# Will this change to a Trainium2 kernel pass its check?

The kernel runs 3 model parts in a row (pe, gru, lumina) on the 8 cores of one Trainium2 chip. It is written with Tile and Bass and kept as a source tree under src/, which a build step joins into one file. The check builds it, runs it in the instruction-level simulator with the race detector on, and compares the outputs with a reference. The source before the change passes.

## The change

~~~diff
--- a/src/common/banks.py
+++ b/src/common/banks.py
@@ -10,7 +10,7 @@
     ("max_first", (1, 2, 3, 4), "att", "att", ("max",)),
     ("score", (3, 4, 5), "att", "att", ("max_first",)),
     ("out", (6, 7), "att", "att", ()),
-    ("mod", (5,), "att", "att", ("score",)),
+    ("mod", (5, 7), "att", "att", ("score", "out")),
     ("own", (1, 2), "att", "att", ("max", "max_first")),
     ("wo0", (0,), "att", "att", ("max",)),
     ("norm0", (1, 2), "att", "att", ("max", "max_first", "own")),
--- a/src/lumina/mod.py
+++ b/src/lumina/mod.py
@@ -1,7 +1,8 @@
 from src.common import banks, vectors
 from src.common.names import ACT, P
 from src.lumina.config import GAIN_A, GAIN_M, KC, SHIFT_A, SHIFT_M
-BANK = banks.of("mod")
+BANKS = banks.of("mod")
+THIRD = 384
 def vector(k, which, c=0, count=1):
     at = KC * which + c
     return k.sb.l_mod[:, :, :].rearrange("p r j -> p (r j)")[:, at : at + count]
@@ -14,21 +15,27 @@
     k.pool.chain(nc.gpsimd.tensor_mul(sb.l_c0[:, :], sb.l_th[:, :], cond))
     k.pool.chain(nc.gpsimd.tensor_add(sb.l_c0[:, :], sb.l_c0[:, :], cond))
     return k.pool.mark(nc.gpsimd.tensor_scalar_mul(sb.l_silu[:, :], sb.l_c0[:, :], 0.5))
-def chunk(k, j, silu):
-    nc, sb = k.nc, k.sb
+def rows(k, silu, part):
+    nc, sb, n = k.nc, k.sb, THIRD
     k.pe.after(k.pool, silu)
     for i in range(3):
         k.stream.wait(k.pe, f"l_mod{i}")
+    ps = sb.bank(BANKS[part % 2])[:, 0:n]
     for c in range(KC):
-        inst = nc.tensor.matmul(sb.bank(BANK)[:, j : j + 1], lhsT=sb.l_w_mod[:, c, j * P : (j + 1) * P], rhs=sb.l_silu[:, c : c + 1], start=(c == 0), stop=(c == KC - 1))
-    return inst
-def columns(k, silu, blocks):
-    for j in blocks:
-        inst = chunk(k, j, silu)
+        j, lhs = c % 4, sb.l_silu[:, c : c + 1].broadcast_to([P, 32])
+        rhs = sb.l_w_mod[:, c, part * n : (part + 1) * n]
+        inst = nc.tensor.matmul(ps[32 * j : 32 * j + 32], lhsT=lhs, rhs=rhs, start=c < 4, stop=c >= KC - 4, skip_group_check=True)
+    k.act.after(k.pe, k.pe.mark(inst))
+    return k.act.mark(nc.scalar.copy(sb.l_mrow[:, part * n : (part + 1) * n], ps))
+def columns(k, mark):
+    nc, sb = k.nc, k.sb
+    k.pe.after(k.act, mark)
+    for j in range(9):
+        inst = nc.tensor.matmul(sb.bank(BANKS[1])[:, j : j + 1], lhsT=sb.l_mrow[:, j * P : (j + 1) * P], rhs=sb.k_32th[:, :], start=True, stop=True)
     return k.pe.mark(inst)
 def keep(k, mark):
     k.dve.after(k.pe, mark)
-    return k.dve.mark(k.nc.vector.tensor_add(k.sb.l_modown[:, :], k.sb.bank(BANK)[:, 0:9], vectors.col(k, "lumina_b_mod", 0, 9)))
+    return k.dve.mark(k.nc.vector.tensor_add(k.sb.l_modown[:, :], k.sb.bank(BANKS[1])[:, 0:9], vectors.col(k, "lumina_b_mod", 0, 9)))
 def send(k, read, past):
     for line, m in (*past, (k.dve, read)):
         k.pool.after(line, m)
--- a/src/lumina/plan.py
+++ b/src/lumina/plan.py
@@ -11,6 +11,7 @@
     ("l_w_up", W0 + 59904, (P, 12, 512), BF, "gru", "l_ff"),
     ("l_w_down", W0 + 72192, (P, 4, 1536), BF, "gru", "l_down"),
     ("l_silu", 3264, (P, 12), BF, "start", "wo"),
+    ("l_mrow", A0 + 52736, (P, 1152), BF, "att", "att"),
     ("l_modown", 3296, (P, 9), F32, "start", "gru"),
     ("l_mod", 3360, (P, 8, 9), F32, "start", "end"),
     ("l_g1", 3648, (P, 12), F32, "start", "end"),
--- a/src/pe/first.py
+++ b/src/pe/first.py
@@ -1,5 +1,4 @@
 from src.common import banks, rope, vectors
-from src.common.warm import warm
 from src.lumina import mod
 from src.pe import attention, norm, project
 from src.pe.config import CHUNKS, TILES, by_block
@@ -28,18 +27,19 @@
     def turn(self, t):
         norm.turn(self.k, self.n, t, banks.of("tile"), project.BANK_SPARE, IDLE.get(t, 0))
     def bias(self):
-        project.fold_bias(self.k, self.fold, self.loads.qkv, self.loads.early)
+        for load in (self.loads.qkv, self.loads.early):
+            load.done(self.k.pe)
+        project.fold_bias(self.k, self.fold)
+    def columns(self):
+        project.fold_columns(self.k, self.fold)
     def gain(self):
-        project.fold_gain(self.k, self.fold, self.loads.early)
-    def more_gain(self):
-        project.fold_more(self.k, self.fold)
+        project.fold_gain(self.k, self.fold, self.loads.qkv, self.loads.early)
     def ready(self, i):
-        self.k.pe.after(self.k.act, self.fold.bias)
         self.k.pe.after(self.k.act, self.n.copied[min(4 * i + 3, TILES - 1)])
         for pair in self.fold.scaled:
             self.k.pe.after(*pair)
     def product(self, i, which):
-        project.product(self.k, self.p, i, CHUNKS[i], which)
+        project.product(self.k, self.p, i, CHUNKS[i], which, self.fold)
     def value_product(self, i, *tiles):
         self.marks[i] = project.value_product(self.k, self.p, i, CHUNKS[i], tiles)
     def values(self, i):
@@ -74,17 +74,16 @@
     f.stats(3)
     f.scale(2)
     f.turn(2)
+    f.scale(3)
+    f.turn(3)
+    f.gain()
+    f.bias()
     f.stats(4)
-    f.bias()
-    f.scale(3)
-    f.gain()
-    f.turn(3)
-    f.more_gain()
     f.spread(0, 0, 1, 2, 3)
+    f.columns()
     f.stats(5)
     f.scale(4)
     f.stats(6)
-    warm(k, project.BANK_SPARE, 6)
     f.ready(0)
     f.product(0, 1)
     f.turn(4)
--- a/src/pe/layer.py
+++ b/src/pe/layer.py
@@ -39,7 +39,7 @@
         k.pool.after(k.dve, projected.turns[2, 0].raw)
         k.sp.after(k.pool, k.pool.mark(nc.gpsimd.memset(sb.pe_xo[:, 1], 0.0)))
         load.own_rows(k, loads.own)
-        k.stream.each(down, 3, 2)
+        k.stream.each(down, 3, 2, [(k.pe, k.mod)])
     projected.late[2] = load_behind_projections
     def after_maxes():
         own.append(output.Own(k, loads.own, s.wide.read[s.wide.count - 1]))
@@ -47,15 +47,17 @@
         own.append(t)
         products = [lambda m=m: t.products(range(m, m + 2), free) for m in range(0, 8, 2)]
         return [*own[0].calls(), *products, lambda: t.residual(own[0].mark)]
-    def columns(*blocks):
-        k.mod = mod.columns(k, projected.silu, blocks)
-    for i in range(5):
-        projected.beside[i] = lambda i=i: columns(*range(2 * i, min(2 * i + 2, 9)))
-    projected.beside[5] = lambda: read.append(mod.keep(k, k.mod))
+    def columns():
+        k.mod = mod.columns(k, rows[-1])
+        read.append(mod.keep(k, k.mod))
+    rows = []
+    for i in range(3):
+        projected.beside[i] = lambda i=i: rows.append(mod.rows(k, projected.silu, i))
+    projected.beside[4] = columns
     attention.run(k, projected, s, after_maxes, read)
     (own, first_tokens), read = own, read[0]
     k.x.off(k.sp, "mix2")
-    k.stream.each(down_last, 2, 8, [(k.pe, k.mod)])
+    k.stream.each(down_last, 2, 8)
     h2, parts = output.run(k, s, own.mark, first_tokens, lambda i, ready: mlp.first_part(k, i, ready), lambda mark, cols: mlp.move_residual(k, mark, cols))
     mod.send(k, read, [h2])
     act = mlp.up(k, h2, parts)
--- a/src/pe/plan.py
+++ b/src/pe/plan.py
@@ -5,16 +5,17 @@
 DN_COLS = 6 * P
 ROWS = (
     ("w_qkv", W_QKV, (P, 3, 8, P), BF, "start", "qkv"),
+    ("w_qkvg", W_DN + 27648, (P, 3, 8, P), BF, "start", "qkv"),
     ("w_o", W_O, (P, 8, 1024), BF, "start", "wo"),
     ("w_up", W_UP, (P, 8, 8, 512), BF, "start", "up"),
     ("w_dn_last", W_DN, (P, 32, 2 * P), BF, "att", "l_wo"),
     ("w_dn", W_DN + 16384, (P, 32, DN_COLS), BF, "att", "down"),
     ("pe_x", X_TILES, (P, 10, 1024), BF, "start", "qkv"),
     ("pe_hT", A0, (P, 8, 1280), BF, "start", "qkv"),
-    ("pe_hn", W_DN + 32768, (P, 4, 1024), BF, "start", "qkv"),
+    ("pe_hn", W_DN + 33792, (P, 4, 1024), BF, "start", "qkv"),
     ("pe_qb", A0 + 20736, (P, 2, 2, 512), BF, "start", "qkv"),
     ("pe_t1", A0 + 26624, (P, 2, 512), BF, "start", "qkv"),
-    ("pe_t2", W_DN + 40960, (P, 2, 512), BF, "start", "qkv"),
+    ("pe_t2", W_DN + 41984, (P, 2, 512), BF, "start", "qkv"),
     ("pe_cvb", A0 + 28672, (P, P), F32, "start", "qkv"),
     ("pe_qa", A0 + 29184, (P, 2, 1280), BF, "start", "att"),
     ("pe_ka", A0 + 34304, (P, 2, 1280), BF, "start", "att"),
@@ -24,7 +25,7 @@
     ("pe_mixall", A0 + 49664, (P, 8, 160), BF, "start", "wo"),
     ("v_bqkv", A0 + 53504, (1, 3, P), BF, "start", "qkv"),
     ("pe_angn", A0 + 52224, (P, 2, 10, 32), BF, "start", "qkv"),
-    ("pe_angx", W_DN + 43008, (P, 8, 2, 32, 2), BF, "start", "qkv"),
+    ("pe_angx", A0 + 42080, (P, 8, 2, 32, 2), BF, "start", "qkv"),
     ("pe_PT0", A0, (P, 10, 512), BF, "att", "att"),
     ("pe_PT1", A0 + 10240, (P, 10, 512), BF, "att", "att"),
     ("pe_m2", A0 + 20480, (P, 2, 4, 2), F32, "att", "att"),
--- a/src/pe/project.py
+++ b/src/pe/project.py
@@ -2,14 +2,12 @@
 from src.common.names import ACT, ALU, P
 from src.pe.config import KC
 BANK_Q, BANK_K, BANKS_TURN, BANK_V, BANK_SPARE = (banks.of(n) for n in ("q", "k", "pair", "v", "spare"))
-BY_ACT, BY_DVE = range(2), (range(2, 4), range(4, KC))
+BY_DVE, BY_POOL = range(5), range(5, KC)
 class Fold:
-    scaled, bias = [], 0
-def fold_bias(k, f, weights, early):
+    scaled, bias, cqk = [], 0, 0
+def fold_bias(k, f):
     nc, sb = k.nc, k.sb
-    weights.done(k.pe)
-    early.done(k.pe)
-    ps, pv = sb.bank(BANK_Q), sb.bank(BANK_K)[:, 0:P]
+    ps, pv = sb.bank(BANKS_TURN[0]), sb.bank(BANKS_TURN[1])[:, 0:P]
     for i in range(2):
         for c in range(KC):
             nc.tensor.matmul(ps[:, i : i + 1], lhsT=sb.w_qkv[:, i, c], rhs=sb.v_ba[:, c : c + 1], start=(c == 0), stop=False)
@@ -20,33 +18,32 @@
     f.v = k.pe.mark(nc.tensor.matmul(pv, lhsT=sb.k_ones[0:1, :], rhs=sb.v_bqkv[:, 2], start=False, stop=True))
     k.act.after(k.pe, f.v)
     f.bias = k.act.mark(nc.scalar.copy(sb.pe_cvb[:, :], pv))
-def fold_gain(k, f, early):
+def fold_columns(k, f):
+    k.dve.after(k.pe, f.qk)
+    f.cqk = k.dve.mark(k.nc.vector.tensor_copy(k.sb.v_cqk[:, :], k.sb.bank(BANKS_TURN[0])[:, 0:2]))
+def fold_gain(k, f, weights, early):
     nc, sb = k.nc, k.sb
     early.done(k.dve)
     gains = k.dve.chain(nc.vector.tensor_copy(sb.v_gaf[:, :], sb.v_ga[:, :]))
-    k.act.after(k.dve, gains)
-    for c in BY_ACT:
-        inst = nc.scalar.activation(out=sb.w_qkv[:, :, c], in_=sb.w_qkv[:, :, c], func=ACT.Copy, scale=sb.v_gaf[:, c : c + 1])
-    f.scaled = [(k.act, k.act.mark(inst))]
-    k.dve.after(k.pe, f.v)
-    nc.vector.tensor_copy(sb.v_cqk[:, :], sb.bank(BANK_Q)[:, 0:2])
-    fold_more(k, f, BY_DVE[0])
-def fold_more(k, f, chunks=BY_DVE[1]):
-    for c in chunks:
-        inst = k.nc.vector.tensor_scalar_mul(k.sb.w_qkv[:, :, c], k.sb.w_qkv[:, :, c], k.sb.v_gaf[:, c : c + 1])
-    f.scaled.append((k.dve, k.dve.mark(inst)))
+    for line, engine, chunks in ((k.dve, nc.vector, BY_DVE), (k.pool, nc.gpsimd, BY_POOL)):
+        weights.done(line)
+        line.after(k.dve, gains)
+        for c in chunks:
+            inst = engine.tensor_scalar_mul(sb.w_qkvg[:, :, c], sb.w_qkv[:, :, c], sb.v_gaf[:, c : c + 1])
+        f.scaled.append((line, line.mark(inst)))
 class Chunks:
     def __init__(self):
         self.raw, self.angled, self.turns, self.values = {}, {}, {}, {}
-def product(k, s, i, chunk, which):
+def product(k, s, i, chunk, which, f):
     nc, sb = k.nc, k.sb
     _, _, t0, n, _, _ = chunk
     ps = sb.bank((BANK_Q, BANK_K)[which])[:, 0:n]
     k.pe.after(k.act, s.raw.get((i - 1, which)))
     for c in range(KC):
-        inst = nc.tensor.matmul(ps, lhsT=sb.w_qkv[:, which, c], rhs=sb.pe_hT[:, c, t0 : t0 + n], start=(c == 0), stop=(c == KC - 1))
+        inst = nc.tensor.matmul(ps, lhsT=sb.w_qkvg[:, which, c], rhs=sb.pe_hT[:, c, t0 : t0 + n], start=(c == 0), stop=(c == KC - 1))
     k.act.after(k.pe, k.pe.mark(inst))
     k.act.after(k.dve, s.angled.get((i - 2, which)))
+    k.act.after(k.dve, f.cqk)
     s.raw[i, which] = k.act.mark(nc.scalar.activation(out=sb.pe_qb[:, i % 2, which, 0:n], in_=ps, func=ACT.Identity, bias=sb.v_cqk[:, which : which + 1], scale=1.0))
 def value_product(k, s, i, chunk, tiles):
     nc, sb = k.nc, k.sb
@@ -56,7 +53,7 @@
     for t in tiles:
         for c in range(KC):
             at = t0 + t * P
-            inst = nc.tensor.matmul(ps[:, t * P : (t + 1) * P], lhsT=sb.pe_hT[:, c, at : at + P], rhs=sb.w_qkv[:, 2, c], start=(c == 0), stop=(c == KC - 1))
+            inst = nc.tensor.matmul(ps[:, t * P : (t + 1) * P], lhsT=sb.pe_hT[:, c, at : at + P], rhs=sb.w_qkvg[:, 2, c], start=(c == 0), stop=(c == KC - 1))
     return k.pe.mark(inst)
 def angled(k, s, i, chunk, tables, which):
     sb = k.sb
~~~

## Review

The change moves tiles, banks and waits. Which tiles does src/pe/plan.py place, at which offsets and until which stage?

~~~text
$ cat -n src/pe/plan.py | sed -n '1,52p'
1	from src.common.names import BF, F32, P
2	from src.pe.config import FIRST
3	W_QKV, W_O, W_UP, W_DN, A0 = 4096, 10240, 26624, 92160, 157696
4	X_TILES = W_DN + 45056
5	DN_COLS = 6 * P
6	ROWS = (
7	    ("w_qkv", W_QKV, (P, 3, 8, P), BF, "start", "qkv"),
8	    ("w_o", W_O, (P, 8, 1024), BF, "start", "wo"),
9	    ("w_up", W_UP, (P, 8, 8, 512), BF, "start", "up"),
10	    ("w_dn_last", W_DN, (P, 32, 2 * P), BF, "att", "l_wo"),
11	    ("w_dn", W_DN + 16384, (P, 32, DN_COLS), BF, "att", "down"),
12	    ("pe_x", X_TILES, (P, 10, 1024), BF, "start", "qkv"),
13	    ("pe_hT", A0, (P, 8, 1280), BF, "start", "qkv"),
14	    ("pe_hn", W_DN + 32768, (P, 4, 1024), BF, "start", "qkv"),
15	    ("pe_qb", A0 + 20736, (P, 2, 2, 512), BF, "start", "qkv"),
16	    ("pe_t1", A0 + 26624, (P, 2, 512), BF, "start", "qkv"),
17	    ("pe_t2", W_DN + 40960, (P, 2, 512), BF, "start", "qkv"),
18	    ("pe_cvb", A0 + 28672, (P, P), F32, "start", "qkv"),
19	    ("pe_qa", A0 + 29184, (P, 2, 1280), BF, "start", "att"),
20	    ("pe_ka", A0 + 34304, (P, 2, 1280), BF, "start", "att"),
21	    ("pe_va", A0 + 39424, (P, 10, 2, 66), BF, "start", "att"),
22	    ("pe_cosT", A0 + 44544, (P, 1280), BF, "start", "qkv"),
23	    ("pe_sinT", A0 + 47104, (P, 1280), BF, "start", "qkv"),
24	    ("pe_mixall", A0 + 49664, (P, 8, 160), BF, "start", "wo"),
25	    ("v_bqkv", A0 + 53504, (1, 3, P), BF, "start", "qkv"),
26	    ("pe_angn", A0 + 52224, (P, 2, 10, 32), BF, "start", "qkv"),
27	    ("pe_angx", W_DN + 43008, (P, 8, 2, 32, 2), BF, "start", "qkv"),
28	    ("pe_PT0", A0, (P, 10, 512), BF, "att", "att"),
29	    ("pe_PT1", A0 + 10240, (P, 10, 512), BF, "att", "att"),
30	    ("pe_m2", A0 + 20480, (P, 2, 4, 2), F32, "att", "att"),
31	    ("pe_m1", A0 + 20608, (P, 2, 4), BF, "att", "att"),
32	    ("pe_mixt", A0 + 20672, (P, 4, P), BF, "att", "att"),
33	    ("pe_rl", A0 + 21696, (P, 2, 4), F32, "att", "att"),
34	    ("pe_mix", A0 + 24768, (P, 8, 160), BF, "att", "wo"),
35	    ("pe_xo", A0 + 44544, (P, 2, 1024), BF, "att", "att"),
36	    ("pe_x2e", W_QKV, (P, 8, 160), F32, "att", "up"),
37	    ("pe_x2", A0, (P, 8, 160), F32, "up", "l_wo"),
38	    ("pe_c0", A0 + 21728, (P, 8, FIRST), F32, "att", "wo"),
39	    ("pe_x2b0", A0 + 27328, (P, 8, FIRST), BF, "att", "att"),
40	    ("pe_sq0", A0 + 42080, (P, 8, FIRST), BF, "att", "wo"),
41	    ("pe_h2a", A0 + 43104, (P, 8, FIRST), BF, "att", "wo"),
42	    ("pe_rs0", A0 + 52224, (P, 2, FIRST), F32, "att", "wo"),
43	    ("pe_x2b", A0 + 5120, (P, 8, 96), BF, "wo", "wo"),
44	    ("pe_c", A0 + 7680, (P, 8, 64), F32, "wo", "wo"),
45	    ("pe_cb", A0 + 11776, (P, 8, 32), F32, "wo", "wo"),
46	    ("pe_sq", A0 + 12800, (P, 8, 96), BF, "wo", "wo"),
47	    ("pe_h2", A0 + 15360, (P, 8, 96), BF, "wo", "up"),
48	    ("pe_rstd", A0 + 17920, (P, 2, 96), F32, "wo", "wo"),
49	    ("pe_hid", A0 + 29184, (P, 32, 160), BF, "wo", "l_wo"),
50	    ("pe_y0", A0 + 19200, (P, 8, 160), BF, "down", "l_wo"),
51	    ("pe_y0n", A0 + 21760, (P, 2, 1024), BF, "down", "l_wo"),
52	)
~~~

Which banks does each stage own in src/common/banks.py and what checks that table?

~~~text
$ cat -n src/common/banks.py | sed -n '1,71p'
1	from src.common.stages import STAGES
2	ROWS = (
3	    ("tile", (0, 1), "start", "qkv", ()),
4	    ("q", (2,), "start", "qkv", ()),
5	    ("k", (3,), "start", "qkv", ()),
6	    ("pair", (4, 5), "start", "qkv", ()),
7	    ("v", (6,), "start", "qkv", ()),
8	    ("spare", (7,), "start", "qkv", ()),
9	    ("max", (0, 1, 2), "att", "att", ()),
10	    ("max_first", (1, 2, 3, 4), "att", "att", ("max",)),
11	    ("score", (3, 4, 5), "att", "att", ("max_first",)),
12	    ("out", (6, 7), "att", "att", ()),
13	    ("mod", (5,), "att", "att", ("score",)),
14	    ("own", (1, 2), "att", "att", ("max", "max_first")),
15	    ("wo0", (0,), "att", "att", ("max",)),
16	    ("norm0", (1, 2), "att", "att", ("max", "max_first", "own")),
17	    ("wo1", (0,), "wo", "wo", ()),
18	    ("norm1", (1, 2), "wo", "wo", ()),
19	    ("up0", (3, 4, 0, 1), "wo", "up", ("wo1", "norm1")),
20	    ("wo2", (5,), "wo", "wo", ()),
21	    ("norm2", (6, 7), "wo", "wo", ()),
22	    ("up", (2, 5, 6, 7), "up", "up", ()),
23	    ("down", (0, 1, 2, 3), "down", "down", ()),
24	    ("rows0", (4, 7), "gru_out", "gru_out", ()),
25	    ("gate_rx", (0, 1), "gru", "gru", ()),
26	    ("gate_z", (2, 3), "gru", "gru", ()),
27	    ("gate_h", (4,), "gru", "gru", ()),
28	    ("state", (5, 6), "down", "gru", ()),
29	    ("warm_gru", (7,), "gru", "gru", ()),
30	    ("shift", (7, 3), "gru", "gru", ("gate_z", "warm_gru")),
31	    ("angles", (1,), "gru", "gru", ("gate_rx",)),
32	    ("late", (1, 3), "gru", "gru_out", ("gate_rx", "gate_z", "shift", "angles")),
33	    ("norm_x", (0, 2), "gru_out", "l_in", ()),
34	    ("rows1_late", (5,), "gru_out", "l_in", ()),
35	    ("down_last", (5,), "l_in", "l_qkv", ("rows1_late",)),
36	    ("warm_in", (3,), "l_in", "l_in", ()),
37	    ("pack", (0, 1, 2), "l_qkv", "l_qkv", ()),
38	    ("mean", (3, 4), "l_qkv", "l_qkv", ()),
39	    ("l_v", (6, 7), "l_qkv", "l_qkv", ()),
40	    ("l_score", (0, 1, 2), "l_att", "l_att", ()),
41	    ("l_max", (3, 4, 6), "l_att", "l_att", ()),
42	    ("l_out", (3, 4, 5), "l_att", "l_att", ("l_max",)),
43	    ("l_row", (7, 2), "l_att", "l_att", ("l_score",)),
44	    ("warm_att", (7,), "l_att", "l_att", ("l_row",)),
45	    ("early", (7,), "l_att", "l_att", ("l_row", "warm_att")),
46	    ("part", (0, 1, 2, 6), "l_wo", "l_wo", ()),
47	    ("sum", (7, 0), "l_wo", "l_wo", ("part",)),
48	    ("rows1_early", (2,), "l_wo", "l_wo", ("part",)),
49	    ("l_norm", (3, 4), "l_wo", "l_wo", ()),
50	    ("warm_wo2", (5,), "l_wo", "l_wo", ()),
51	    ("down_late", (5,), "l_wo", "l_wo", ("warm_wo2",)),
52	    ("shift2", (6,), "l_wo", "l_wo", ("part",)),
53	    ("rows0_late", (6,), "l_wo", "l_wo", ("part", "shift2")),
54	    ("gate", (0, 2), "l_ff", "l_ff", ()),
55	    ("gated", (1, 6), "l_ff", "l_ff", ()),
56	    ("part2", (3, 4, 5, 7), "l_down", "l_down", ()),
57	    ("sum2", (0, 6), "l_down", "l_down", ()),
58	    ("rows2", (1, 2, 3, 4), "l_down", "l_down", ("part2",)),
59	)
60	def checked(rows):
61	    stage, table = STAGES.index, {}
62	    for i, (name, banks, first, last, _) in enumerate(rows):
63	        for other, others, a, b, _ in rows[:i]:
64	            meet = stage(first) <= stage(b) and stage(a) <= stage(last) and set(banks) & set(others)
65	            assert not meet or other in rows[i][4], (other, name)
66	        table[name] = banks
67	    return table
68	TABLE = checked(ROWS)
69	def of(name):
70	    banks = TABLE[name]
71	    return banks[0] if len(banks) == 1 else banks
~~~

In which order does src/pe/layer.py emit the loads, the projections and the columns of mod?

~~~text
$ cat -n src/pe/layer.py | sed -n '1,72p'
1	from src.common import consts, tables, vectors
2	from src.common.lines import Batch
3	from src.gru import layer as gru_layer
4	from src.lumina import layer as lumina_layer
5	from src.lumina import load as lumina_load
6	from src.lumina import mod
7	from src.pe import attention, first, load, mlp, output
8	from src.pe.config import TILES
9	class Loads:
10	    def __init__(self, k):
11	        tc = k.tc
12	        self.early, self.late, self.consts, self.qkv = (Batch(tc, n) for n in ("early", "late", "consts", "qkv"))
13	        self.angles, self.own = Batch(tc, "angles"), Batch(tc, "own")
14	        self.x = [Batch(tc, f"x{t}") for t in range(TILES)]
15	def start(k):
16	    loads = Loads(k)
17	    load.x_and_weights(k, loads.x, loads.qkv, lambda: vectors.load_early(k, loads.early))
18	    consts.load(k, loads.consts)
19	    tables.use(k, tables.GATES)
20	    load.angles(k, loads.angles)
21	    k.pid = k.nc.partition_id()
22	    for key, out, in_ in lumina_load.mod_weights(k):
23	        k.stream.push(key, out, in_)
24	    vectors.load_late(k, loads.late)
25	    return loads
26	def run(k):
27	    nc, sb = k.nc, k.sb
28	    loads = start(k)
29	    loads.x[TILES - 1].done(k.sp)
30	    down, down_last = load.down_weights(k)
31	    for key, out, in_ in (*load.output_weights(k), *load.up_weights(k)):
32	        k.stream.push(key, out, in_)
33	    projected, s = first.run(k, loads)
34	    own, read = [], []
35	    def load_behind_projections():
36	        k.sp.after(k.pe, projected.last)
37	        k.sp.after(k.pe, projected.turns[2, 0].turned)
38	        k.sp.after(k.dve, projected.turns[2, 0].raw)
39	        k.pool.after(k.dve, projected.turns[2, 0].raw)
40	        k.sp.after(k.pool, k.pool.mark(nc.gpsimd.memset(sb.pe_xo[:, 1], 0.0)))
41	        load.own_rows(k, loads.own)
42	        k.stream.each(down, 3, 2)
43	    projected.late[2] = load_behind_projections
44	    def after_maxes():
45	        own.append(output.Own(k, loads.own, s.wide.read[s.wide.count - 1]))
46	        t, free = output.Tokens(k, 0, k.dve), [s.narrow.read[s.narrow.count - 1]]
47	        own.append(t)
48	        products = [lambda m=m: t.products(range(m, m + 2), free) for m in range(0, 8, 2)]
49	        return [*own[0].calls(), *products, lambda: t.residual(own[0].mark)]
50	    def columns(*blocks):
51	        k.mod = mod.columns(k, projected.silu, blocks)
52	    for i in range(5):
53	        projected.beside[i] = lambda i=i: columns(*range(2 * i, min(2 * i + 2, 9)))
54	    projected.beside[5] = lambda: read.append(mod.keep(k, k.mod))
55	    attention.run(k, projected, s, after_maxes, read)
56	    (own, first_tokens), read = own, read[0]
57	    k.x.off(k.sp, "mix2")
58	    k.stream.each(down_last, 2, 8, [(k.pe, k.mod)])
59	    h2, parts = output.run(k, s, own.mark, first_tokens, lambda i, ready: mlp.first_part(k, i, ready), lambda mark, cols: mlp.move_residual(k, mark, cols))
60	    mod.send(k, read, [h2])
61	    act = mlp.up(k, h2, parts)
62	    tables.use(k, tables.GATES)
63	    for line in (k.act, k.dve):
64	        k.x.departed(line, k.x.so_far())
65	        k.x.off(line, "mix2")
66	    gru_layer.prefetch(k, lumina_load.projection_weights(k))
67	    lumina_layer.prefetch_early(k)
68	    k.gains = mod.gains(k)
69	    entry = gru_layer.Entry(k, gru_layer.small_loads(k, [(k.pe, k.up_done[0])]))
70	    angles = lumina_layer.Angles(k)
71	    y = mlp.down(k, act, entry.chunk)
72	    return y, entry, angles
~~~

pe_hn, pe_t2 and w_qkvg stack from W_DN + 27648 up to 44032, below pe_x, but w_qkvg lies inside w_dn; l_mrow (A0 + 52736, 2304 bytes) covers part of pe_angn and v_bqkv; pe_angx meets pe_sq0 and pe_h2a; banks 5 and 7 now meet score and out. What does run in src/pe/first.py emit after line 80?

~~~text
$ cat -n src/pe/first.py | sed -n '80,153p'
80	    f.gain()
81	    f.turn(3)
82	    f.more_gain()
83	    f.spread(0, 0, 1, 2, 3)
84	    f.stats(5)
85	    f.scale(4)
86	    f.stats(6)
87	    warm(k, project.BANK_SPARE, 6)
88	    f.ready(0)
89	    f.product(0, 1)
90	    f.turn(4)
91	    f.product(0, 0)
92	    f.scale(5)
93	    f.turn(5)
94	    f.table(0)
95	    f.stats(7)
96	    f.spread(1, 0, 1)
97	    f.scale(6)
98	    f.turn(6)
99	    f.value_product(0, 0, 1)
100	    f.stats(8)
101	    f.spread(1, 2, 3)
102	    f.scale(7)
103	    f.turn(7)
104	    f.value_product(0, 2, 3)
105	    f.angled(0, 1)
106	    f.angled(0, 0)
107	    f.stats(9)
108	    f.scale(8)
109	    f.summed(0, 1)
110	    f.summed(0, 0, k.dve)
111	    f.table(1)
112	    f.spread(2, 0, 1, 2, 3)
113	    f.blank(6, 7, 8)
114	    f.ready(1)
115	    f.product(1, 1)
116	    f.turn(8)
117	    f.scale(9)
118	    f.turn(9)
119	    f.angled(1, 1)
120	    f.product(1, 0)
121	    s = attention.begin(k, f.p, f.n)
122	    s.early(k, 2)
123	    f.summed(1, 1)
124	    f.table(2)
125	    f.ready(2)
126	    f.product(2, 1)
127	    f.angled(1, 0)
128	    s.early(k, 2)
129	    f.values(0)
130	    f.summed(1, 0)
131	    f.product(2, 0)
132	    f.angled(2, 1)
133	    s.early(k, 1)
134	    f.vectors()
135	    f.summed(2, 1)
136	    s.early(k, 1)
137	    f.value_product(1, 0, 1)
138	    s.early(k, 2)
139	    f.value_product(1, 2, 3)
140	    f.values(1)
141	    p = f.p
142	    k.norms, p.tables = f.n, f.tables[2]
143	    def value_product():
144	        f.value_product(2, 0, 1)
145	        p.last = f.marks[2]
146	    def queries():
147	        f.angled(2, 0)
148	        k.pe.after(k.pool, k.cols)
149	        f.summed(2, 0, bank=project.BANK_SPARE)
150	    none = lambda: None
151	    p.beside = [*(none,) * 6, value_product]
152	    p.late = {0: queries, 1: lambda: f.values(2)}
153	    return p, s
~~~

Which banks of score and out does the attention code use?

~~~text
$ cat -n src/pe/attention.py | sed -n '1,80p'
1	from collections import defaultdict
2	from src.common import banks, softmax, tables
3	from src.common.names import AXIS, P
4	from src.pe.config import CHUNKS, SCALE, TILES
5	PIECES = ((0, 512), (512, 768))
6	BANKS_NARROW, BANKS_WIDE, BANKS_FIRST = banks.of("max")[:1], banks.of("max")[1:2], banks.of("max_first")[::2]
7	BANKS_SCORE, BANKS_OUT, BANKS_EARLY = banks.of("score"), banks.of("out"), banks.of("tile")
8	JOBS = [(j, h) for j in range(len(CHUNKS)) for h in range(2)]
9	LAST = len(CHUNKS) - 1
10	EACH = 65
11	WAIT, SPARE = 2, 11
12	EARLY = 2
13	DIVIDE, TURN = 1, 2
14	class State:
15	    def __init__(self, k):
16	        self.narrow, self.wide, self.wide_first = (softmax.Pass(slots) for slots in (BANKS_NARROW, BANKS_WIDE, BANKS_FIRST))
17	        self.score_ring, self.early_ring = softmax.Pass(BANKS_SCORE), softmax.Pass(BANKS_EARLY)
18	        self.rows, self.scored, self.weighed, self.divided, self.turned, self.kept = {}, {}, {}, {}, {}, {}
19	        self.first, self.maxes, row = [], [], None
20	        for i, job in enumerate(JOBS):
21	            first, second, finish = max_units(k, self, job, i < EARLY)
22	            self.first += first if i < EARLY else []
23	            units = second if i < EARLY else [unit for pair in zip(first, second) for unit in pair]
24	            self.maxes += [*units[:2], *([row] if row else []), *units[2:]]
25	            row = finish
26	        self.maxes += [lambda: None, row]
27	    def early(self, k, count):
28	        for _ in range(count):
29	            self.first.pop(0)()
30	def max_units(k, s, job, early):
31	    sb, nc = k.sb, k.nc
32	    j, h = job
33	    _, _, t0, n, _, _ = CHUNKS[j]
34	    tiles = n // P
35	    m, marks = sb.pe_m1[:, h, 0:tiles], []
36	    def unit(t, i):
37	        k0, width = PIECES[i]
38	        ring = ((s.early_ring if early else s.narrow), (s.wide if s.score_ring.count else s.wide_first))[i]
39	        softmax.max_unit(k, ring, sb.pe_qa[:, h, t0 + t * P : t0 + (t + 1) * P], sb.pe_ka[:, h], k0, width, sb.pe_m2[:, h, t, i : i + 1])
40	        if (t, i) == (tiles - 1, 1):
41	            k.dve.after(*ring.read[ring.count - 1])
42	            marks.append(k.dve.mark(nc.vector.reduce_max(out=m, in_=sb.pe_m2[:, h, 0:tiles], axis=AXIS.X)))
43	    def finish():
44	        s.rows[job] = k.act, softmax.max_rows(k, m, marks[0], tiles, s.narrow, sb.pe_qa[64:65, h, t0 : t0 + n], k.act)
45	    return [lambda t=t: unit(t, 0) for t in range(tiles)], [lambda t=t: unit(t, 1) for t in range(tiles)], finish
46	def units_of(job):
47	    tiles = 512 // CHUNKS[job[0]][3]
48	    return [(job, t, tiles) for t in range(0, TILES, tiles)]
49	def score(k, s, job, t, tiles):
50	    sb, (j, h) = k.sb, job
51	    _, _, t0, n, _, _ = CHUNKS[j]
52	    probs = (sb.pe_PT0, sb.pe_PT1)[h]
53	    if t == 0:
54	        k.pe.after(*s.rows[job])
55	    free = (k.pe, s.weighed.get((j - 1, h, t + tiles - 1)))
56	    keys = [sb.pe_ka[:, h, u * P : (u + 1) * P] for u in range(t, t + tiles)]
57	    s.scored[job, t] = softmax.score_unit(k, s.score_ring, sb.pe_qa[:, h, t0 : t0 + n], keys, n, SCALE, probs[:, t : t + tiles, 0:n], free)
58	def outputs(k, job):
59	    tiles = CHUNKS[job[0]][3] // P
60	    return k.sb.bank(BANKS_OUT[job[1]])[:, 0 : tiles * EACH].rearrange("p (t e) -> p t e", e=EACH)
61	def value(k, s, job, t, tiles):
62	    sb, (j, h) = k.sb, job
63	    n = CHUNKS[j][3]
64	    probs, out = (sb.pe_PT0, sb.pe_PT1)[h], outputs(k, job)
65	    if t == 0:
66	        k.pe.after(k.dve, s.divided.get((j - 1, h)))
67	        for pair in s.kept.get(j - 1, ()) if h == 1 else ():
68	            k.pe.after(*pair)
69	    for u in range(t, t + tiles):
70	        inst = softmax.weigh_unit(k, out, sb.pe_va[:, u, h, 0:EACH], probs[:, u, 0:n], s.scored[job, t], u == 0, u == TILES - 1)
71	    s.weighed[j, h, t + tiles - 1] = k.pe.mark(inst)
72	def divide(k, s, job):
73	    sb, (j, h) = k.sb, job
74	    out = outputs(k, job)
75	    tiles = out.shape[1]
76	    rec = sb.pe_rl[:, h, 0:tiles]
77	    k.dve.after(k.pe, s.weighed[j, h, TILES - 1])
78	    k.dve.after(k.pe, s.turned.get(j - 1))
79	    k.dve.chain(k.nc.vector.reciprocal(rec, out[:, :, 64]))
80	    wide = rec.unsqueeze(2).broadcast_to([P, tiles, 64])
~~~

The read of src/pe/attention.py lines 1-80 left open how far the late half of attention keeps its banks. What follows in src/pe/attention.py after line 80, and where are beside and late called?

~~~text
$ cat -n src/pe/attention.py | sed -n '80,148p'
80	    wide = rec.unsqueeze(2).broadcast_to([P, tiles, 64])
81	    s.divided[job] = k.dve.mark(k.nc.vector.tensor_mul(sb.pe_mixt[:, 0:tiles, 64 * h : 64 * h + 64], out[:, :, 0:64], wide))
82	def turn(k, s, j):
83	    sb, tiles = k.sb, CHUNKS[j][3] // P
84	    k.pe.after(k.dve, s.divided[j, 1])
85	    for t in range(tiles):
86	        inst = k.nc.tensor.transpose(turned(k, j, t), sb.pe_mixt[:, t], sb.k_ident[:, :])
87	    s.turned[j] = k.pe.mark(inst)
88	def turned(k, j, t):
89	    bank, at = (BANKS_OUT[1 - t], 0) if j == LAST else (BANKS_OUT[1], t)
90	    return k.sb.bank_bf(bank)[:, at * P : (at + 1) * P]
91	def keep(k, s, j):
92	    sb, nc, (_, _, _, n, each, own) = k.sb, k.nc, CHUNKS[j]
93	    s.kept[j] = []
94	    parts = ((0, 1, k.act, nc.scalar.copy), (1, 1, k.dve, nc.vector.tensor_copy)) if j == LAST else ((0, n // P, k.dve, nc.vector.tensor_copy),)
95	    for t, tiles, line, copy in parts:
96	        owners = P // each
97	        src = k.sb.bank_bf(BANKS_OUT[1 - t])[:, 0 : tiles * P].rearrange("p (c w) -> p c w", w=each)
98	        line.after(k.pe, s.turned[j])
99	        s.kept[j].append((line, line.mark(copy(sb.pe_mix[:, owners * t : owners * (t + tiles), own : own + each], src))))
100	    for pair in s.kept[j]:
101	        k.pool.after(*pair)
102	    k.x.scatter(f"mix{j}", sb.pe_mixall[:, :, own : own + each], sb.pe_mix[:, :, own : own + each], apart=j == LAST)
103	def begin(k, p, n):
104	    for which in range(2):
105	        p.turns[0, which].hold(k.pe)
106	    k.pe.after(k.pool, p.blank)
107	    k.pe.after(k.act, n.copied[TILES - 1])
108	    return State(k)
109	def run(k, p, s, after_maxes, read):
110	    for i in (1, 2):
111	        p.turns[i, 1].hold(k.pe)
112	    for which in range(2):
113	        k.pe.after(k.act, p.raw[2, which])
114	    k.pe.after(*s.early_ring.read[s.early_ring.count - 1])
115	    tables.use(k, tables.ATTENTION)
116	    maxes = s.maxes
117	    units = [unit for job in JOBS for unit in units_of(job)]
118	    later, last = defaultdict(list), []
119	    for call in p.beside:
120	        maxes.pop(0)()
121	        call()
122	    k.pe.after(*s.wide_first.read[s.wide_first.count - 1])
123	    k.pe.after(k.dve, read[0])
124	    beside = len(maxes)
125	    for i in range(len(units) + 2 + TURN):
126	        for call in later[i]:
127	            call()
128	        if i < len(units):
129	            score(k, s, *units[i])
130	        if i in p.late:
131	            p.late[i]()
132	        while maxes and len(maxes) > beside - (i + 1 - WAIT) * beside / (len(units) - SPARE - WAIT):
133	            maxes.pop(0)()
134	            if not maxes:
135	                last = after_maxes()
136	        if last:
137	            last.pop(0)()
138	        if 2 <= i < len(units) + 2:
139	            job, t, tiles = units[i - 2]
140	            k.pe.after(k.dve, p.values[2])
141	            value(k, s, job, t, tiles)
142	            if t + tiles == TILES:
143	                later[i + DIVIDE].append(lambda job=job: divide(k, s, job))
144	                if job[1] == 1:
145	                    later[i + TURN] += [lambda j=job[0]: turn(k, s, j), lambda j=job[0]: keep(k, s, j)]
146	    for call in last:
147	        call()
148	    return s
~~~

The diff gives the new fold code only in part. How do summed and the rest of src/pe/project.py up to line 80 use the pair, k and q banks, and which waits stand there?

~~~text
$ cat -n src/pe/project.py | sed -n '1,80p'
1	from src.common import banks, rope
2	from src.common.names import ACT, ALU, P
3	from src.pe.config import KC
4	BANK_Q, BANK_K, BANKS_TURN, BANK_V, BANK_SPARE = (banks.of(n) for n in ("q", "k", "pair", "v", "spare"))
5	BY_ACT, BY_DVE = range(2), (range(2, 4), range(4, KC))
6	class Fold:
7	    scaled, bias = [], 0
8	def fold_bias(k, f, weights, early):
9	    nc, sb = k.nc, k.sb
10	    weights.done(k.pe)
11	    early.done(k.pe)
12	    ps, pv = sb.bank(BANK_Q), sb.bank(BANK_K)[:, 0:P]
13	    for i in range(2):
14	        for c in range(KC):
15	            nc.tensor.matmul(ps[:, i : i + 1], lhsT=sb.w_qkv[:, i, c], rhs=sb.v_ba[:, c : c + 1], start=(c == 0), stop=False)
16	        inst = nc.tensor.matmul(ps[:, i : i + 1], lhsT=sb.v_bqkv[:, i], rhs=sb.k_ones[0:1, 0:1], start=False, stop=True)
17	    f.qk = k.pe.mark(inst)
18	    for c in range(KC):
19	        nc.tensor.matmul(pv, lhsT=sb.v_ba[:, c : c + 1].broadcast_to([P, P]), rhs=sb.w_qkv[:, 2, c], start=(c == 0), stop=False)
20	    f.v = k.pe.mark(nc.tensor.matmul(pv, lhsT=sb.k_ones[0:1, :], rhs=sb.v_bqkv[:, 2], start=False, stop=True))
21	    k.act.after(k.pe, f.v)
22	    f.bias = k.act.mark(nc.scalar.copy(sb.pe_cvb[:, :], pv))
23	def fold_gain(k, f, early):
24	    nc, sb = k.nc, k.sb
25	    early.done(k.dve)
26	    gains = k.dve.chain(nc.vector.tensor_copy(sb.v_gaf[:, :], sb.v_ga[:, :]))
27	    k.act.after(k.dve, gains)
28	    for c in BY_ACT:
29	        inst = nc.scalar.activation(out=sb.w_qkv[:, :, c], in_=sb.w_qkv[:, :, c], func=ACT.Copy, scale=sb.v_gaf[:, c : c + 1])
30	    f.scaled = [(k.act, k.act.mark(inst))]
31	    k.dve.after(k.pe, f.v)
32	    nc.vector.tensor_copy(sb.v_cqk[:, :], sb.bank(BANK_Q)[:, 0:2])
33	    fold_more(k, f, BY_DVE[0])
34	def fold_more(k, f, chunks=BY_DVE[1]):
35	    for c in chunks:
36	        inst = k.nc.vector.tensor_scalar_mul(k.sb.w_qkv[:, :, c], k.sb.w_qkv[:, :, c], k.sb.v_gaf[:, c : c + 1])
37	    f.scaled.append((k.dve, k.dve.mark(inst)))
38	class Chunks:
39	    def __init__(self):
40	        self.raw, self.angled, self.turns, self.values = {}, {}, {}, {}
41	def product(k, s, i, chunk, which):
42	    nc, sb = k.nc, k.sb
43	    _, _, t0, n, _, _ = chunk
44	    ps = sb.bank((BANK_Q, BANK_K)[which])[:, 0:n]
45	    k.pe.after(k.act, s.raw.get((i - 1, which)))
46	    for c in range(KC):
47	        inst = nc.tensor.matmul(ps, lhsT=sb.w_qkv[:, which, c], rhs=sb.pe_hT[:, c, t0 : t0 + n], start=(c == 0), stop=(c == KC - 1))
48	    k.act.after(k.pe, k.pe.mark(inst))
49	    k.act.after(k.dve, s.angled.get((i - 2, which)))
50	    s.raw[i, which] = k.act.mark(nc.scalar.activation(out=sb.pe_qb[:, i % 2, which, 0:n], in_=ps, func=ACT.Identity, bias=sb.v_cqk[:, which : which + 1], scale=1.0))
51	def value_product(k, s, i, chunk, tiles):
52	    nc, sb = k.nc, k.sb
53	    _, _, t0, n, _, _ = chunk
54	    ps = sb.bank(BANK_V)[:, 0:n]
55	    k.pe.after(k.dve, s.values.get(i - 1))
56	    for t in tiles:
57	        for c in range(KC):
58	            at = t0 + t * P
59	            inst = nc.tensor.matmul(ps[:, t * P : (t + 1) * P], lhsT=sb.pe_hT[:, c, at : at + P], rhs=sb.w_qkv[:, 2, c], start=(c == 0), stop=(c == KC - 1))
60	    return k.pe.mark(inst)
61	def angled(k, s, i, chunk, tables, which):
62	    sb = k.sb
63	    _, _, t0, n, _, _ = chunk
64	    cols, before = slice(t0, t0 + n), s.turns.get((i - 1, which))
65	    k.dve.after(k.act, tables)
66	    s.angled[i, which] = rope.products(
67	        k, sb.pe_qb[:, i % 2, which, 0:n], (k.act, s.raw[i, which]), sb.pe_cosT[:, cols], sb.pe_sinT[:, cols],
68	        sb.pe_t1[:, which, 0:n], sb.pe_t2[:, which, 0:n], before.turned if before else None,
69	    )
70	def summed(k, s, i, chunk, which, line, bank=None):
71	    sb = k.sb
72	    _, _, t0, n, _, _ = chunk
73	    cols, dst, before = slice(t0, t0 + n), (sb.pe_qa, sb.pe_ka)[which], s.turns.get((i - 1, which))
74	    if before:
75	        before.hold(k.pe)
76	    outs = [(slice(0, 64), dst[0:64, 0, cols], line), (slice(64, 128), dst[0:64, 1, cols], line)]
77	    bank = BANKS_TURN[which] if bank is None else bank
78	    s.turns[i, which] = rope.add(k, s.angled[i, which], bank, n, sb.pe_t1[:, which, 0:n], sb.pe_t2[:, which, 0:n], outs)
79	def values(k, s, i, chunk, mark, bias):
80	    nc, sb = k.nc, k.sb
~~~

Where l_mrow, l_w_mod and the other tiles of this half lie was not shown by the pe plan. Which rows does src/lumina/plan.py hold?

~~~text
$ cat -n src/lumina/plan.py | sed -n '1,77p'
1	from src.common.names import BF, F32, P
2	from src.pe.plan import A0, W_DN
3	W0 = 68608
4	V0 = 4096
5	L0, L1 = A0, A0 + 29184 + 18048
6	ROWS = (
7	    ("l_w_qkv", W0, (P, 12, 576), BF, "down", "l_qkv"),
8	    ("l_w_o", W0 + 13824, (P, 2, 1536), BF, "down", "l_wo"),
9	    ("l_w_mod", W_DN, (P, 12, 1152), BF, "start", "qkv"),
10	    ("l_w_gate", W0 + 47616, (P, 12, 512), BF, "gru", "l_ff"),
11	    ("l_w_up", W0 + 59904, (P, 12, 512), BF, "gru", "l_ff"),
12	    ("l_w_down", W0 + 72192, (P, 4, 1536), BF, "gru", "l_down"),
13	    ("l_silu", 3264, (P, 12), BF, "start", "wo"),
14	    ("l_modown", 3296, (P, 9), F32, "start", "gru"),
15	    ("l_mod", 3360, (P, 8, 9), F32, "start", "end"),
16	    ("l_g1", 3648, (P, 12), F32, "start", "end"),
17	    ("l_g2", 3712, (P, 12), F32, "start", "end"),
18	    ("l_th", 3776, (P, 12), F32, "start", "gru"),
19	    ("l_c0", 3872, (P, 12), F32, "start", "gru"),
20	    ("l_nT", L0 + 25856, (P, 6, 32), BF, "l_in", "l_in"),
21	    ("l_cx", L0 + 26240, (P, 6, 32), F32, "l_in", "l_in"),
22	    ("l_sqx", L0 + 27008, (P, 6, 32), BF, "l_in", "l_in"),
23	    ("l_rx", L0 + 27392, (P, 2, 32), F32, "l_in", "l_in"),
24	    ("l_nall", L0 + 7680, (P, 8, 6, 32), BF, "up", "l_qkv"),
25	    ("l_sh", 3936, (P, 12), BF, "start", "end"),
26	    ("l_brow", W0 + 22272, (P, 576), BF, "gru", "l_qkv"),
27	    ("l_f0", L0 + 5120, (P, 576), F32, "gru", "l_in"),
28	    ("l_f1", L0 + 10752, (P, 576), F32, "gru", "l_in"),
29	    ("l_f2", L0 + 13056, (P, 576), F32, "gru", "l_in"),
30	    ("l_f3", L0 + 15360, (P, 576), F32, "gru", "l_in"),
31	    ("l_f4", L0 + 52480, (P, 576), F32, "gru", "l_in"),
32	    ("l_f5", W0 + 19968, (P, 576), F32, "gru", "l_in"),
33	    ("l_xT", L1, (P, 12, 32), BF, "l_in", "l_wo"),
34	    ("l_angx", W0 + 84480, (P, 8, 2, 32, 2), BF, "gru", "l_in"),
35	    ("l_angn", L0 + 7424, (P, 2, 2, 32), BF, "up", "l_in"),
36	    ("l_cosT", W0 + 86784, (P, 256), BF, "gru", "l_qkv"),
37	    ("l_sinT", W0 + 87296, (P, 256), BF, "gru", "l_qkv"),
38	    ("l_recv", V0, (P, 8, 384), BF, "l_in", "l_down"),
39	    ("l_h2all", V0 + 6144, (P, 8, 12, 32), BF, "l_in", "l_ff"),
40	    ("l_sq", V0 + 18432, (P, 3, 256), BF, "l_qkv", "l_qkv"),
41	    ("l_rs", V0 + 19968, (P, 3, 256), F32, "l_qkv", "l_qkv"),
42	    ("l_ln", V0 + 23040, (P, 3, 256), F32, "l_qkv", "l_qkv"),
43	    ("l_qg", V0 + 26112, (P, 3, 256), BF, "l_qkv", "l_qkv"),
44	    ("l_t1", V0 + 27648, (P, 3, 256), BF, "l_qkv", "l_qkv"),
45	    ("l_t2", V0 + 29184, (P, 3, 256), BF, "l_qkv", "l_qkv"),
46	    ("l_qa", W_DN + 19456, (P, 3, 256), BF, "gru", "l_att"),
47	    ("l_ka", W_DN + 20992, (P, 3, 256), BF, "gru", "l_att"),
48	    ("l_va", W_DN + 22528, (P, 2, 3, 128), BF, "gru", "l_att"),
49	    ("l_PT", V0 + 35328, (P, 3, 2, 256), BF, "l_att", "l_att"),
50	    ("l_lnr", V0 + 38400, (P, 2, 256), F32, "l_att", "l_att"),
51	    ("l_rl", V0 + 40448, (P, 2, 256), F32, "l_att", "l_att"),
52	    ("l_m2", V0 + 42496, (P, 6), BF, "l_att", "l_att"),
53	    ("l_mix", V0 + 42528, (P, 2, 256), BF, "l_in", "l_wo"),
54	    ("l_send", V0 + 43552, (P, 8, 12, 32), BF, "l_wo", "l_down"),
55	    ("l_x2", V0 + 18432, (P, 12, 32), F32, "l_wo", "l_down"),
56	    ("l_x2b", V0 + 19968, (P, 12, 32), BF, "l_wo", "l_wo"),
57	    ("l_c", V0 + 20736, (P, 12, 32), F32, "l_wo", "l_wo"),
58	    ("l_sq2", V0 + 22272, (P, 12, 32), BF, "l_wo", "l_wo"),
59	    ("l_rstd", V0 + 23040, (P, 2, 32), F32, "l_wo", "l_wo"),
60	    ("l_rsall", V0 + 33536, (P, 8, 32), F32, "l_in", "l_ff"),
61	    ("l_u", V0 + 19968, (P, 2, 256), F32, "l_ff", "l_ff"),
62	    ("l_sh2", 1312, (P, 12), BF, "start", "end"),
63	    ("l_bgu", 1280, (P, 8), F32, "start", "end"),
64	    ("l_h2", V0 + 23296, (P, 12, 32), BF, "l_wo", "l_wo"),
65	    ("l_hid", V0 + 24064, (P, 4, 256), BF, "l_ff", "l_down"),
66	    ("l_sg", V0 + 26112, (P, 2, 256), F32, "l_ff", "l_ff"),
67	    ("l_y", V0 + 29696, (P, 12, 32), BF, "l_down", "end"),
68	    ("l_yn", V0 + 30464, (32, 1536), BF, "l_down", "end"),
69	)
70	AFTER_TRUNK = ("l_recv", "l_h2all", "l_rsall", "l_u", "l_bgu", "l_PT", "l_lnr", "l_rl", "l_m2", "l_send", "l_x2", "l_x2b", "l_c", "l_sq2", "l_rstd", "l_h2", "l_hid", "l_sg", "l_y", "l_yn", "g_yT")
71	def trunk_use(rows):
72	    return [row[0] for row in rows if row[0] not in AFTER_TRUNK]
73	HEADS_USE = ("k_mats", "k_minus", "v_cols", "pe_x2", "pe_y0", "g_hT", "g_w_o", "g_b_o", "g_yT", "l_qa", "l_ka", "l_va", "l_m2", "l_PT", "l_lnr", "l_rl", "l_mix", "l_w_o", "l_send", "l_recv")
74	MIDDLE_USE = ("k_mats", "k_eps", "v_cols", "w_dn_last", "pe_hid", "pe_x2", "pe_y0", "pe_y0n", "g_yT", "g_y1", "l_mod", "l_g2", "l_recv", "l_x2", "l_xT", "l_x2b", "l_c", "l_sq2", "l_rstd", "l_h2", "l_h2all", "l_rsall", "l_w_gate", "l_w_up", "l_sh2", "l_bgu")
75	TAIL_USE = (
76	    "k_mats", "l_mod", "l_recv", "l_x2", "l_h2all", "l_rsall", "l_u", "l_bgu", "l_w_gate", "l_w_up", "l_w_down", "l_sg", "l_hid", "l_send", "l_y", "l_yn",
77	)
~~~

The lines show that part 0 and part 2 of mod.rows both use bank 5, with beside[0] and beside[2], while rows waits for the pool and the stream. Do softmax.max_unit and max_rows put any wait for the act line on the tensor engine between them?

~~~text
$ cat -n src/common/softmax.py | sed -n '1,58p'
1	from src.common.names import ACT, AXIS, P
2	class Pass:
3	    def __init__(self, banks):
4	        self.banks, self.count, self.written, self.read = banks, 0, {}, {}
5	    def take(self, k):
6	        u = self.count
7	        self.count += 1
8	        if u >= len(self.banks):
9	            k.pe.after(*self.read[u - len(self.banks)])
10	        return u, self.banks[u % len(self.banks)]
11	def max_unit(k, ring, q, keys, k0, n, out):
12	    nc = k.nc
13	    u, bank = ring.take(k)
14	    ps = k.sb.bank(bank, -(-n // 512))
15	    for at in range(0, n, 512):
16	        m = min(512, n - at)
17	        inst = nc.tensor.matmul(ps[:, at : at + m], lhsT=q, rhs=keys[:, k0 + at : k0 + at + m], start=True, stop=True)
18	    ring.written[u] = k.pe.mark(inst)
19	    k.dve.after(k.pe, ring.written[u])
20	    ring.read[u] = (k.dve, k.dve.mark(nc.vector.reduce_max(out=out, in_=ps[:, 0:n], axis=AXIS.X)))
21	def max_rows(k, m, mark, count, ring, q_row, copier):
22	    nc = k.nc
23	    u, bank = ring.take(k)
24	    ps = k.sb.bank(bank)[:, 0 : count * P]
25	    k.pe.after(k.dve, mark)
26	    for i in range(count):
27	        lhs = m[:, i : i + 1].broadcast_to([P, P])
28	        inst = nc.tensor.matmul(ps[:, i * P : (i + 1) * P], lhsT=lhs, rhs=k.sb.k_minus[:, :], start=True, stop=True)
29	    ring.written[u] = k.pe.mark(inst)
30	    copier.after(k.pe, ring.written[u])
31	    copy = nc.scalar.copy if copier is k.act else nc.vector.tensor_copy
32	    ring.read[u] = (copier, copier.mark(copy(q_row, ps[64:65])))
33	    return ring.read[u][1]
34	def score_unit(k, ring, q, keys, n, scale, probs, probs_free):
35	    nc = k.nc
36	    u, bank = ring.take(k)
37	    ps = k.sb.bank(bank)[:, 0 : len(keys) * n].rearrange("p (t n) -> p t n", n=n)
38	    for t, tile in enumerate(keys):
39	        inst = nc.tensor.matmul(ps[:, t], lhsT=tile, rhs=q, start=True, stop=True)
40	    ring.written[u] = k.pe.mark(inst)
41	    k.act.after(k.pe, ring.written[u])
42	    k.act.after(*probs_free)
43	    ring.read[u] = (k.act, k.act.mark(nc.scalar.activation(out=probs, in_=ps, func=ACT.Exp, scale=scale)))
44	    return ring.read[u][1]
45	def value_unit(k, out, values, probs, probs_mark, first, last):
46	    k.pe.after(k.act, probs_mark)
47	    return k.pe.mark(k.nc.tensor.matmul(out, lhsT=values, rhs=probs, start=first, stop=last))
48	def weigh_unit(k, out, values, probs, mark, first, last):
49	    k.pe.after(k.act, mark)
50	    for t in range(out.shape[1]):
51	        inst = k.nc.tensor.matmul(out[:, t], lhsT=probs[:, t * P : (t + 1) * P], rhs=values, start=first and t == 0, stop=last, skip_group_check=True)
52	    return inst
53	def halves(odd):
54	    return (slice(64, 128), slice(0, 64)) if odd else (slice(0, 64), slice(64, 128))
55	def log(k, out, sums):
56	    return k.nc.scalar.activation(out=out, in_=sums, func=ACT.Ln)
57	def inverse(k, out, logs):
58	    return k.nc.scalar.activation(out=out, in_=logs, func=ACT.Exp, scale=-1.0)
~~~

The new row of banks reuses bank 5 after the projections. Which waits does rope.add give its bank, what does hold release, and which engine reads pe_angn and writes pe_angx in spread?

~~~text
$ cat -n src/common/rope.py | sed -n '1,50p'
1	from src.common.names import P
2	class Tables:
3	    def __init__(self, wide, bank):
4	        self.wide, self.bank, self.turned, self.copied = wide, bank, 0, 0
5	    def spread(self, k, jobs, parts=range(4)):
6	        nc, copies = k.nc, [(i, h) for i in range(len(jobs)) for h in range(2)]
7	        k.pool.after(k.pe, self.turned)
8	        for i, h in (copies[part] for part in parts):
9	            angles = jobs[i][0]
10	            n = angles.shape[1]
11	            src = angles.unsqueeze(3).broadcast_to([P, n, 32, 2])
12	            spread = k.pool.mark(nc.gpsimd.tensor_copy(self.wide[:, 4 * i : 4 * i + n, h], src))
13	        return lambda: self.turn(k, jobs, spread)
14	    def turn(self, k, jobs, spread):
15	        nc, sb = k.nc, k.sb
16	        k.pe.after(k.pool, spread)
17	        k.pe.after(k.act, self.copied)
18	        ps = sb.bank_bf(self.bank)
19	        for i, (angles, _) in enumerate(jobs):
20	            for t in range(angles.shape[1]):
21	                src = self.wide[:, 4 * i + t].rearrange("p h i two -> p (h i two)")
22	                inst = nc.tensor.transpose(ps[:, (4 * i + t) * P : (4 * i + t + 1) * P], src, sb.k_ident[:, :])
23	        self.turned = k.pe.mark(inst)
24	        k.act.after(k.pe, self.turned)
25	        for i, (angles, out) in enumerate(jobs):
26	            cols = ps[:, 4 * i * P : (4 * i + angles.shape[1]) * P]
27	            self.copied = k.act.mark(nc.scalar.copy(out, cols.rearrange("p (t c b) -> p t c b", c=8, b=16)))
28	        return self.copied
29	class Turn:
30	    def __init__(self, raw, turned, read):
31	        self.raw, self.turned, self.read = raw, turned, read
32	    def hold(self, line):
33	        for pair in self.read:
34	            line.after(*pair)
35	def products(k, raw, raw_mark, cos, sin, t1, t2, free):
36	    k.dve.after(*raw_mark)
37	    k.dve.after(k.pe, free)
38	    k.nc.vector.tensor_mul(t1, raw, cos)
39	    return k.dve.mark(k.nc.vector.tensor_mul(t2, raw, sin))
40	def add(k, mark, bank, n, t1, t2, outs):
41	    nc, sb = k.nc, k.sb
42	    ps = sb.bank(bank)[:, 0:n]
43	    k.pe.after(k.dve, mark)
44	    nc.tensor.matmul(ps, lhsT=sb.k_ident[:, :], rhs=t1, start=True, stop=False)
45	    turned = k.pe.mark(nc.tensor.matmul(ps, lhsT=sb.k_turn[:, :], rhs=t2, start=False, stop=True))
46	    read = []
47	    for rows, dst, line in outs:
48	        line.after(k.pe, turned)
49	        read.append((line, line.mark((nc.scalar.copy if line is k.act else nc.vector.tensor_copy)(dst, ps[rows]))))
50	    return Turn(mark, turned, read)
~~~

softmax.py and rope.py put no act wait on the tensor engine between beside[0] and beside[2]. Part 0 and part 2 of rows share bank 5, so an act wait of the tensor engine between them would be decisive. Where in src/ does k.pe wait for k.act, or for a mark held in a ring?

~~~text
$ grep -rnE 'k\.pe\.after\(k\.act|pe\.after\(\*|hold\(k\.pe|dve\.after\(k\.act' src
src/pe/first.py:40:            self.k.pe.after(*pair)
src/pe/first.py:56:        k.pe.after(k.act, self.angles.copied)
src/pe/norm.py:35:    k.pe.after(k.act, s.copied.get(t - 2))
src/pe/output.py:10:        k.pe.after(*free)
src/pe/output.py:43:            k.pe.after(*pair)
src/pe/output.py:82:        k.pe.after(*pair)
src/pe/mlp.py:20:        k.pe.after(*pair)
src/pe/mlp.py:34:    k.pe.after(*ready)
src/pe/mlp.py:37:        k.pe.after(k.act, act.get(j - 4))
src/pe/mlp.py:64:        k.pe.after(k.act, act[HC // 2])
src/pe/mlp.py:68:                k.pe.after(k.act, act[j])
src/pe/mlp.py:85:                k.pe.after(*pair)
src/pe/project.py:45:    k.pe.after(k.act, s.raw.get((i - 1, which)))
src/pe/project.py:65:    k.dve.after(k.act, tables)
src/pe/project.py:75:        before.hold(k.pe)
src/pe/project.py:86:    k.dve.after(k.act, bias)
src/pe/attention.py:54:        k.pe.after(*s.rows[job])
src/pe/attention.py:68:            k.pe.after(*pair)
src/pe/attention.py:105:        p.turns[0, which].hold(k.pe)
src/pe/attention.py:107:    k.pe.after(k.act, n.copied[TILES - 1])
src/pe/attention.py:111:        p.turns[i, 1].hold(k.pe)
src/pe/attention.py:113:        k.pe.after(k.act, p.raw[2, which])
src/pe/attention.py:114:    k.pe.after(*s.early_ring.read[s.early_ring.count - 1])
src/pe/attention.py:122:    k.pe.after(*s.wide_first.read[s.wide_first.count - 1])
src/gru/output.py:39:    k.pe.after(*mark)
src/gru/layer.py:27:        k.pe.after(k.act, fold.rows)
src/gru/steps.py:28:        k.pe.after(k.act if c < 4 else k.dve, (g.heads if c < 4 else g.tails)[s])
src/gru/steps.py:49:    k.dve.after(k.act, sig_r)
src/gru/steps.py:59:    k.dve.after(k.act, sig_z)
src/gru/steps.py:62:    k.dve.after(k.act, tanh)
src/schedule.py:38:        k.pe.after(k.act, narrow)
src/common/norm.py:50:        k.dve.after(k.act, self.rooted)
src/common/rope.py:17:        k.pe.after(k.act, self.copied)
src/common/softmax.py:9:            k.pe.after(*self.read[u - len(self.banks)])
src/common/softmax.py:46:    k.pe.after(k.act, probs_mark)
src/common/softmax.py:49:    k.pe.after(k.act, mark)
src/lumina/output.py:14:            k.pe.after(*spreads[m - 4])
src/lumina/mlp.py:10:        k.pe.after(*pair)
src/lumina/mlp.py:42:        k.dve.after(k.act, silu[j])
src/lumina/mlp.py:62:            k.pe.after(*spreads[m - 4])
(51 lines in all)
~~~

The grep listed a wait of k.pe for k.act at src/schedule.py line 38 and none in mod.py or max_unit. Does src/schedule.py add any order to the tensor engine at that point, and does a scheduler stand over all waits?

~~~text
$ cat -n src/schedule.py | sed -n '1,79p'
1	from concourse import mybir
2	from src.common import banks, tables
3	from src.common.results import Rows
4	from src.common.sections import passage
5	from src.common.warm import warm
6	from src.gru import layer as gru
7	from src.gru.output import rows as rows_of
8	from src.lumina import enter, fold, plan, project
9	from src.lumina import layer as lumina
10	from src.lumina import mlp as mlp_of_lumina
11	from src.pe import layer as pe
12	from src.pe import mlp
13	def run(k):
14	    with k.tc.manual_schedule(engines={mybir.EngineType.SP}):
15	        stages(k)
16	def stages(k):
17	    sb = k.sb
18	    y0, y0_last, y1 = Rows(k, "y0", 10, 768), Rows(k, "y0_last", 10, 256), Rows(k, "y1", 6, 768)
19	    y2 = [Rows(k, "y2a", 2, 768), Rows(k, "y2b", 2, 768)]
20	    with passage(k, "trunk", plan.trunk_use(sb.rows), (), (y0, y1)):
21	        y, entry, angles = pe.run(k)
22	        angles.spread(k)
23	        ones, folded, y0_rows = enter.blank(k), fold.Fold(k), mlp.RowsOf(k, y, banks.of("rows0"))
24	        weights = lumina.Late(k)
25	        g, late = gru.run(k, entry, weights.beside, folded, angles.make)
26	        x, free = enter.norm_and_send(k, g, late, lambda: y0_rows.turn(range(3)))
27	        weights.behind()
28	        folded.scale()
29	        folded.weights()
30	        last = rows_of(k, sb.l_xT[:, 0:6], (k.dve, x), banks.of("rows1_late"), sb.g_y1[:, 1], k.act)
31	        y0_rows.turn(range(3, 6))
32	        wide, narrow = y0_rows.copy(slice(0, 768))
33	        for line, mark in free:
34	            k.pe.after(line, mark)
35	        project.seed(k, folded, (0,))
36	        seventh = mlp.LateChunk(k, 7, banks.of("down_last"), [(k.act, last)])
37	        seventh.some(20)
38	        k.pe.after(k.act, narrow)
39	        project.seed(k, folded, (1,))
40	        enter.blank_rows(k)
41	        k.x.arrived(k.pool, "nall")
42	        wide_rows, narrow_rows = (0, sb.pe_y0n[:, 0, 0:768], (k.act, wide)), (8, sb.pe_y0n[0:32, 1, 0:768], (k.act, narrow))
43	        k.x.to_first([y0.pieces(k, wide_rows, narrow_rows), y1.pieces(k, (4, sb.g_y1[0:32, 1], (k.act, last)))])
44	        turns, v = project.run(k, folded, angles.mark, ones, seventh.some)
45	    early = gru.Early(k, g)
46	    with passage(k, "heads", plan.HEADS_USE):
47	        lumina.weigh_heads(k, turns, v, early, lambda: mlp.output_chunk(k, y, 7, seventh.ps, seventh.mark))
48	    shifted = []
49	    def send_early():
50	        free = (k.act, k.act.n), (k.dve, k.dve.n)
51	        mark = early.rows()
52	        shifted.append(mlp_of_lumina.shift_columns(k, free))
53	        k.x.arrived(k.pool, "att1")
54	        k.x.to_first([y1.pieces(k, (0, sb.g_y1[0:64, 0], mark))])
55	    with passage(k, "middle", plan.MIDDLE_USE, (y0, y1), (y0_last,)):
56	        sixth = mlp.LateChunk(k, 6, banks.of("down_late"))
57	        x2 = lumina.middle(k, x, send_early, sixth.some)
58	        mlp.output_chunk(k, y, 6, sixth.ps, sixth.mark)
59	        wide, narrow = mlp.late_rows(k, y, banks.of("rows0_late"))
60	        warm(k, banks.of("warm_wo2"), 5)
61	        k.x.arrived(k.pool, "h2b")
62	        y0_last.spread(k, (0, sb.pe_y0n[:, 0, 768:1024], (k.act, wide)), (8, sb.pe_y0n[0:32, 1, 768:1024], (k.act, narrow)))
63	        for out in (y0, y1):
64	            out.arrived(k, k.sp)
65	        k.x.arrived(k.sp, "h2b")
66	        tables.use(k, tables.SILU)
67	    y0.store(k, k.outs[0], slice(0, 768), (k.nc.sync,) * 2)
68	    y1.store(k, k.outs[1])
69	    with passage(k, "wide", (), (y0_last,)):
70	        y0_last.arrived(k, k.sp)
71	    y0_last.store(k, k.outs[0], slice(768, 1024))
72	    with passage(k, "tail", plan.TAIL_USE, y2[:1], y2[1:]):
73	        mlp_of_lumina.run(k, x2, shifted[0], lambda part, rows, *ready: k.x.to_first([y2[part].pieces(k, (0, rows, *ready))]))
74	        k.x.departed(k.pool, k.x.so_far())
75	        y2[0].arrived(k, k.sp)
76	    y2[0].store(k, k.outs[2], slice(0, 768))
77	    with passage(k, "last", (), y2[1:]):
78	        y2[1].arrived(k, k.sp)
79	    y2[1].store(k, k.outs[2], slice(768, 1536), (k.nc.sync, k.nc.scalar))
~~~

src/schedule.py puts no order at the place in question: its wait of line 38 is in a later stage, and manual_schedule opens for the SP engine. What does the check report for the changed kernel?

## Verdict

1. mod.rows puts parts 0, 1, 2 in banks 5, 7, 5; act copies each part to l_mrow. Before, all chunks shared bank 5 in different columns and dve read it once, at the end.
2. Part 2 overwrites bank 5, which act reads for part 0. rows waits for pool and the stream, and copy 0's mark is first awaited in columns, after part 2. Between beside[0] and beside[2] attention.run emits two max units, and the waits of pe in softmax.py lines 8-20 are for dve reads. Nothing orders copy 0 before part 2: this should fire.
3. Bank 5 before part 0: attention.py lines 110-111 hold. Bank 7: columns waits for the last act copy, and line 123 waits for keep.
4. w_qkvg (W_DN + 27648 to 33792) ends at pe_hn and lies in w_dn; layer.py line 36 makes sp wait for projected.last, the value product of chunk 2. l_w_mod is covered by the same wait, since projected.last is a later mark of pe than the k.mod set in beside[4].
5. l_mrow covers pe_angn and v_bqkv: pool's spread precedes silu, which pe awaits, and fold_bias is earlier on pe. pe_angx ends at 44128, below 44544; its last tensor reads precede att.
6. Fold banks 4 and 5: act reads pe_cvb's source before raw, and raw waits for cqk; dve then pe follow raw.
7. Open: the detector's PSUM rule and bf16 rounding of l_mrow. Step 2 weighs most: data race.

Forecast: data race.

## The check

~~~text
tile_stack_pe_gru_lumina.py: 47 modules, 2393 lines
E   concourse.bass_interp.WorkerRaceCondition: Worker process crashed during simulation: 1 (exit code 1), 2 (exit code 1), 3 (exit code 1), 4 (exit code 1), 5 (exit code 1), 6 (exit code 1), 7 (exit code 1), 8 (exit code 1)
E   Worker 1 raised bass_rust.PsumBankConflict: PSUM bank conflict (core 0): PE WRITE(psum_banks) and the earlier Activation READ(psum_banks) both use PSUM bank 5, partitions 0-31, and nothing orders them: the earlier instruction is Activation instruction #36 and engine PE is only synchronized with Activation instructions through #35. Two engines may not access one 2048-byte PSUM bank within the same 32-partition quadrant at the same time, reads included and whether or not their bytes overlap (here partitions 0-127 on Activation and 0-31 on PE): the bank is one single-ported RAM per partition and the hardware does not arbitrate. On trn2 the NEFF runs to completion and NRT reports TRAINIUM_NC_ERROR_TYPE_PSUM_COLLISION (NRT_EXEC_COMPLETED_WITH_ERR, code 1004), a colliding read can return corrupted data and a colliding Activation or DVE write is mostly dropped; measured for every pairing of a PE write, an Activation read or write and a DVE read or write in one block, clean across quadrants and across banks. Order the two with a semaphore wait, or put them on different banks. (neuron-cc'
E   Prior Instruction I-924 : ACT TensorCopy wait:S[line_pe]>=41 out=[dt.bfloat16@timed_kernel/l_mrow_182_set:[[1152, 128], [1, 384]]] in=[dt.float32@psum_banks_set+2560:[[4096, 128], [1, 384]]]  update:S[line_act]++1 layer=timed_kernel
E   Current Instruction I-948 :  PE Matmult out=[dt.float32@psum_banks_set+2560:[[4096, 32], [1, 384]]] in=[dt.bfloat16@timed_kernel/l_w_mod_177_set+768:[[13824, 128], [1, 384]], dt.bfloat16@timed_kernel/l_silu_181_set:[[12, 128], [0, 32]]] start_tensor_calc=True stop_tensor_calc=False tile_size=(128, 32) tile_position=(0, 0)  layer=timed_kernel
E   Prior READ AP: PhysicalAccessPattern(ap=[[4096, 128], [1, 384]], offset=2560, dtype=dt.float32, dynamic_ap_info=None, memref='psum_banks', memsetref='psum_banks_set', shape_register=None, bass_ap=None)
E   Current WRITE AP: PhysicalAccessPattern(ap=[[4096, 32], [1, 384]], offset=2560, dtype=dt.float32, dynamic_ap_info=None, memref='psum_banks', memsetref='psum_banks_set', shape_register=None, bass_ap=None)
E   Prior Instruction Traceback:
E     File "test_sim_stack_pe_gru_lumina.py", line 1161, in test_tile_stack_pe_gru_lumina
E       _rtest()
E     File "test_sim_stack_pe_gru_lumina.py", line 867, in test_tile_stack_pe_gru_lumina
E       _ret = tile_stack_pe_gru_lumina_kernel(tc, ins, outs)
E     File "src/main.py:35, in tile_stack_pe_gru_lumina_kernel
E       schedule__run(k)
E     File "src/schedule.py:15, in schedule__run
E       schedule__stages(k)
E     File "src/schedule.py:21, in schedule__stages
E       y, entry, angles = pe_layer__run(k)
E     File "src/pe/layer.py:57, in pe_layer__run
E       pe_attention__run(k, projected, s, after_maxes, read)
E     File "src/pe/attention.py:121, in pe_attention__run
E       call()
E     File "src/pe/layer.py:55, in <lambda>
E       projected.beside[i] = lambda i=i: rows.append(lumina_mod__rows(k, projected.silu, i))
E     File "src/lumina/mod.py:29, in lumina_mod__rows
E       return k.act.mark(nc.scalar.copy(sb.l_mrow[:, part * n : (part + 1) * n], ps))
E   Current Instruction Traceback:
E     File "test_sim_stack_pe_gru_lumina.py", line 1161, in test_tile_stack_pe_gru_lumina
E       _rtest()
E     File "test_sim_stack_pe_gru_lumina.py", line 867, in test_tile_stack_pe_gru_lumina
E       _ret = tile_stack_pe_gru_lumina_kernel(tc, ins, outs)
E     File "src/main.py:35, in tile_stack_pe_gru_lumina_kernel
E       schedule__run(k)
E     File "src/schedule.py:15, in schedule__run
E       schedule__stages(k)
E     File "src/schedule.py:21, in schedule__stages
E       y, entry, angles = pe_layer__run(k)
E     File "src/pe/layer.py:57, in pe_layer__run
E       pe_attention__run(k, projected, s, after_maxes, read)
E     File "src/pe/attention.py:121, in pe_attention__run
E       call()
...
E       projected.beside[i] = lambda i=i: rows.append(lumina_mod__rows(k, projected.silu, i))
E     File "src/lumina/mod.py:27, in lumina_mod__rows
E       inst = nc.tensor.matmul(ps[32 * j : 32 * j + 32], lhsT=lhs, rhs=rhs, start=c < 4, stop=c >= lumina_config__KC - 4, skip_group_check=True)
E   (The other workers' errors are in this exception's `raised`, and on stderr.)
1 failed
~~~

## Finding the cause

The check confirmed the point of step 2: the tensor engine writes bank 5 for part 2 while the act read of part 0 is unordered. The patch hands the earlier copy marks to mod.rows and awaits the mark of two parts before. Does the check then pass, or name another hazard?

The message names a PE write of bank 5 (l_w_mod offset 768, part 2) against the earlier ACT copy into l_mrow columns 0 to 383 (part 0); PE knows ACT only through #35, the copy is #36. In mod.rows the line that takes BANKS[part % 2] gives parts 0 and 2 the same bank 5, and the function waits for the pool's silu mark and the stream loads, not for an ACT mark. Between beside[0] and beside[2] attention.run emits max units whose PE waits are for DVE reads. The wait for the last copy stands in columns, after part 2. The change set this off: the old code kept nine columns in bank 5 with one DVE read at the end.

~~~diff
--- a/src/lumina/mod.py
+++ b/src/lumina/mod.py
@@ -15,9 +15,11 @@
     k.pool.chain(nc.gpsimd.tensor_mul(sb.l_c0[:, :], sb.l_th[:, :], cond))
     k.pool.chain(nc.gpsimd.tensor_add(sb.l_c0[:, :], sb.l_c0[:, :], cond))
     return k.pool.mark(nc.gpsimd.tensor_scalar_mul(sb.l_silu[:, :], sb.l_c0[:, :], 0.5))
-def rows(k, silu, part):
+def rows(k, silu, part, copied):
     nc, sb, n = k.nc, k.sb, THIRD
     k.pe.after(k.pool, silu)
+    if part >= 2:
+        k.pe.after(k.act, copied[part - 2])
     for i in range(3):
         k.stream.wait(k.pe, f"l_mod{i}")
     ps = sb.bank(BANKS[part % 2])[:, 0:n]
--- a/src/pe/layer.py
+++ b/src/pe/layer.py
@@ -52,7 +52,7 @@
         read.append(mod.keep(k, k.mod))
     rows = []
     for i in range(3):
-        projected.beside[i] = lambda i=i: rows.append(mod.rows(k, projected.silu, i))
+        projected.beside[i] = lambda i=i: rows.append(mod.rows(k, projected.silu, i, rows))
     projected.beside[4] = columns
     attention.run(k, projected, s, after_maxes, read)
     (own, first_tokens), read = own, read[0]
~~~

The check likely passes: part 2 then follows the ACT copy of part 0 in bank 5, and columns already follows the copies of parts 1 and 2. The remaining doubt is the bf16 rounding of l_mrow and any hazard that the first error hid.

~~~text
tile_stack_pe_gru_lumina.py: 47 modules, 2395 lines
Relative error of output 0 in the simulator: 2.944e-03
Relative error of output 1 in the simulator: 4.072e-03
Relative error of output 2 in the simulator: 4.578e-03
1 passed
~~~

The fix was run again with one part left out at a time (lines of the changed kernel):
- src/lumina/mod.py:18: needed; without it: E   TypeError: lumina_mod__rows() takes 3 positional arguments but 4 were given
- src/lumina/mod.py:21: needed; without it: E   concourse.bass_interp.WorkerRaceCondition: Worker process crashed during simulation: 1 (exit code 1), 2 (exit code 1), 3 (exit code 1), 4 (exit code 1), 5 (exit code 1), 6 (exit code 1), 7 (exit c
- src/pe/layer.py:55: needed; without it: E   TypeError: lumina_mod__rows() missing 1 required positional argument: 'copied'

## Why

In src/lumina/mod.py the changed rows picks BANKS[part % 2], so parts 0 and 2 both write PSUM bank 5, while the Activation engine copies part 0 from that bank into l_mrow. Before part 2, rows made the tensor engine wait for the pool's silu mark and the stream loads, but for no Activation mark; the wait in columns came after part 2. The check stopped with WorkerRaceCondition around PsumBankConflict: PE was synchronized with Activation through #35, and the copy was #36. With a wait for copied[part - 2] the check passed; with that wait left out, WorkerRaceCondition came back. In these runs, a PSUM bank written again while another engine's read of its earlier contents was unordered failed, and the version in which the second write waited for that read's mark passed.

Read before the verdict: src/pe/plan.py:1-52, src/common/banks.py:1-71, src/pe/layer.py:1-72, src/pe/first.py:80-153, src/pe/attention.py:1-80, src/pe/attention.py:80-148, src/pe/project.py:1-80, src/lumina/plan.py:1-77, src/common/softmax.py:1-58, src/common/rope.py:1-50, src/schedule.py:1-79.
